# Will this change to a Trainium2 kernel pass its check?

The kernel runs 3 model parts in a row (fastc, vitl, phimoe) on the 8 cores of one Trainium2 chip. It is written with Tile and Bass and kept as a source tree under src/, which a build step joins into one file. The check builds it, runs it in the instruction-level simulator with the race detector on, and compares the outputs with a reference. The source before the change passes.

## The change

~~~diff
--- a/src/common/attention.py
+++ b/src/common/attention.py
@@ -5,6 +5,7 @@
 class Attention:
     def __init__(self, k, tag, heads, queries, keys, scale, mix, also):
         self.k, self.nc, self.f, self.also = k, k.nc, k.flags, also
+        self.dup = 2 // len(heads)
         self.heads, self.keys, self.scale, self.mix = heads, keys, scale, mix
         self.bufs = {n: k.tile(f"{tag}_{n}") for n in names_of(keys)}
         self.units = [(h, at) for at in range(0, queries, Q) for h in range(len(heads))]
@@ -59,7 +60,7 @@
             self.f.wait(self.nc.tensor, "attn_reduced", self.s_count - len(self.slots) + 1)
             for a in range(0, width, 512):
                 w = min(512, width - a)
-                mm = self.nc.tensor.matmul(slot[:, a : a + w], lhsT=q[0:D, at + qb * QB : at + qb * QB + QB], rhs=kk[0:D, start + a : start + a + w], start=True, stop=True)
+                mm = self.nc.tensor.matmul(slot[:, a : a + w], lhsT=q[:, at + qb * QB : at + qb * QB + QB], rhs=kk[:, start + a : start + a + w], start=True, stop=True)
             self.s_count = self.f.up("attn_scored", mm)
     def top(self, u, qb):
         nc, neg, part = self.nc, self.bufs["negmax"], self.bufs.get("part")
@@ -123,32 +124,35 @@
         o = self.o[:, 0 : 2 * (D + 1)].rearrange("p (b d) -> p b d", d=D + 1)
         self.f.up("attn_rec", nc.vector.reciprocal(rec[:, u % 2, :], o[:, :, D : D + 1].rearrange("p b o -> p (b o)")))
         self.f.wait(nc.vector, "attn_rec", u + 1)
-        wide = rec[:, u % 2, :].unsqueeze(2).to_broadcast([128, 2, D])
-        self.f.up("attn_norm", nc.vector.tensor_tensor(mixq[:, g % 2, :, h * D : h * D + D], o[:, :, 0:D], wide, OP.mult))
+        shape = [128, 2, self.dup, D]
+        wide = rec[:, u % 2, :].unsqueeze(2).unsqueeze(3).to_broadcast(shape)
+        out = mixq[:, g % 2, :, h * D : h * D + D * self.dup].rearrange("p b (e d) -> p b e d", d=D)
+        self.f.up("attn_norm", nc.vector.tensor_tensor(out, o[:, :, 0:D].unsqueeze(2).to_broadcast(shape), wide, OP.mult))
     def turn(self, u):
         if (u + 1) % len(self.heads):
             return
-        nc, g, w = self.nc, u // len(self.heads), D * len(self.heads)
+        nc, g = self.nc, u // len(self.heads)
         self.f.wait(nc.tensor, "attn_norm", u + 1)
         self.f.wait(nc.tensor, "attn_row", self.m_count)
+        self.f.wait(nc.tensor, "attn_evac", self.evacs)
         out = self.r[:, 256:384].bitcast(BF16)
         for qb in range(2):
-            mm = nc.tensor.transpose(out[0:w, qb * QB : qb * QB + QB], self.bufs["mixq"][:, g % 2, qb, :], self.k.tile("eye")[:])
+            mm = nc.tensor.transpose(out[:, qb * QB : qb * QB + QB], self.bufs["mixq"][:, g % 2, qb, :], self.k.tile("eye")[:])
         self.f.up("attn_turned", mm)
     def evac(self, u):
         if (u + 1) % len(self.heads):
             return
-        nc, g, w = self.nc, u // len(self.heads), D * len(self.heads)
-        self.f.wait(nc.vector, "attn_turned", g + 1)
+        nc, g = self.nc, u // len(self.heads)
+        self.f.wait(nc.scalar, "attn_turned", g + 1)
         _, at = self.units[u]
         out = self.r[:, 256:384].bitcast(BF16)
-        self.evacs = self.f.up("attn_evac", nc.vector.tensor_copy(self.mix(at), out[0:w, 0:Q]))
-def plan(tag, heads, units, keys, first, last):
+        self.evacs = self.f.up("attn_evac", nc.scalar.copy(self.mix(at), out[:, 0:Q]))
+def plan(tag, units, keys, first, last):
     shapes = dict(
         negmax=([128, 2 * units], BF16),
         part=([128, 2, 4], F32),
         prob=([128, 2, keys // 128, Q], BF16),
-        mixq=([128, 2, 2, D * heads], BF16),
+        mixq=([128, 2, 2, 2 * D], BF16),
         rec=([128, 2, 2], F32),
     )
     return [Buf(f"{tag}_{n}", *shapes[n], first, last) for n in names_of(keys)]
--- a/src/common/context.py
+++ b/src/common/context.py
@@ -1,11 +1,12 @@
 from src.common.arena import Arena
+from src.common.exchange import Exchange
 from src.common.flags import Flags
 from src.common.stream import Stream
 class Ctx:
     def __init__(self, tc, ins, outs, stack, bufs, stages):
         self.tc, self.nc, self.ins, self.outs = tc, tc.nc, ins, outs
         self.arena = Arena(tc, stack, bufs, stages)
-        self.flags, self.stream = Flags(tc), Stream(tc)
+        self.flags, self.stream, self.exchange = Flags(tc), Stream(tc), Exchange(tc)
         self.columns, self.act_set = {}, None
     def src(self, name):
         t = self.ins[name]
--- a/src/common/exchange.py
+++ b/src/common/exchange.py
@@ -1,11 +1,20 @@
+from contextlib import ExitStack
 from src.common.types import GROUPS
-def everywhere(k, out, src, pattern, tile):
-    return _broadcast(k, out, src, tile, repeat=pattern)
-def turn_over(k, out, src, pattern, tile):
-    return _broadcast(k, out, src, tile, rearrange=pattern)
-def _broadcast(k, out, src, tile, **how):
-    with k.tc.collective(replica_groups=GROUPS, shared_outs=[tile], sems=1) as cc:
-        (recv,) = cc.sems
-        inc = cc.remote_dma_broadcast_einops(out, src, remote_sem=recv, **how)
-        cc.wait_inc(recv, inc, acquire=[tile])
+class Exchange:
+    def __init__(self, tc):
+        self.tc, self.stack, self.cc, self.landing = tc, None, None, []
+    def open(self, *landing):
+        assert self.cc is None
+        self.stack, self.landing = ExitStack(), [t[:] for t in landing]
+        self.cc = self.stack.enter_context(self.tc.collective(replica_groups=GROUPS, shared_outs=self.landing, sems=1))
+    def everywhere(self, out, src, pattern):
+        return self.send([(out, src)], repeat=pattern)
+    def turn_over(self, pairs, pattern):
+        return self.send(pairs, rearrange=pattern)
+    def send(self, pairs, **how):
+        (recv,) = self.cc.sems
+        inc = sum(self.cc.remote_dma_broadcast_einops(out, src, remote_sem=recv, **how) for out, src in pairs)
+        self.cc.wait_inc(recv, inc, acquire=self.landing)
+        self.stack.close()
+        self.cc = None
 
--- a/src/common/gather.py
+++ b/src/common/gather.py
@@ -1,9 +1,7 @@
-from src.common.types import CORES, GROUPS
+from src.common.types import CORES
 def rows(k, pairs):
-    with k.tc.collective(replica_groups=GROUPS, shared_outs=[a[:] for _, a in pairs], sems=1) as cc:
-        (recv,) = cc.sems
-        inc = [cc.remote_dma_broadcast_einops(a[:], own, remote_sem=recv, repeat="R p f -> S p R f") for own, a in pairs]
-        cc.wait_inc(recv, sum(inc), acquire=[a[:] for _, a in pairs])
+    k.exchange.open(*[a for _, a in pairs])
+    k.exchange.send([(a[:], own) for own, a in pairs], repeat="R p f -> S p R f")
 def store(k, out, tile):
     k.nc.sync.dma_start(out=out.rearrange("(r p) f -> p r f", r=CORES), in_=tile[:])
 
--- a/src/fastc/attend.py
+++ b/src/fastc/attend.py
@@ -2,7 +2,6 @@
 from src.fastc import config as c
 def run(k):
     q, kk, v, nat = (k.tile(n) for n in ("q_aug", "k_aug", "v_ext", "mix_nat"))
-    k.nc.gpsimd.memset(nat[:], 0.0)
     mix = lambda at: nat[:, c.HALO + at : c.HALO + at + 256]
     Attention(k, "fa", [(q, kk, lambda b: v[:, b, :])], c.TOKENS, c.TOKENS, c.SCALE, mix, [v, nat]).run()
 
--- a/src/fastc/config.py
+++ b/src/fastc/config.py
@@ -12,15 +12,15 @@
 SCALE = 0.125
 W_F1UP = Weight("w_f1up", "fastc_w_f1up", D, HID, "cols", 4)
 W_F1DOWN = Weight("w_f1down", "fastc_w_f1down", HID, D, "rows", 4)
-W_O = Weight("w_o", "fastc_w_o", D, D, part=HEAD)
+W_O = Weight("w_o", "fastc_w_o", D, D)
 W_PW1 = Weight("w_pw1", "fastc_w_pw1", D, 2 * D)
 W_PW2 = Weight("w_pw2", "fastc_w_pw2", D, D)
 W_F2UP = Weight("w_f2up", "fastc_w_f2up", D, HID, "cols", 4)
 W_F2DOWN = Weight("w_f2down", "fastc_w_f2down", HID, D, "rows", 4)
 FFN1 = dict(tag="f1", gain="g_f1", bias="b_f1", up=W_F1UP, b_up="b_f1up", down=W_F1DOWN, b_down="b_f1down", n=WIN)
 FFN2 = dict(tag="f2", gain="g_f2", bias="b_f2", up=W_F2UP, b_up="b_f2up", down=W_F2DOWN, n=OUT)
-EARLY = [("g_f1", 4), ("b_f1", 4), ("b_f1up", 16), ("b_f1down", 4), ("g_a", 4), ("b_a", 4), ("b_qk", 1), ("b_o", 4), ("g_c", 4), ("b_c", 4), ("b_pw1", 8)]
-LATE = [("taps", 36), ("g_dw", 4), ("b_dw", 4), ("b_pw2", 4), ("g_f2", 4), ("b_f2", 4), ("b_f2up", 16)]
+EARLY = [("g_f1", 4), ("b_f1", 4), ("b_f1up", 16), ("b_f1down", 4), ("g_a", 4), ("b_a", 4), ("b_qk", 1)]
+LATE = [("b_o", 4), ("g_c", 4), ("b_c", 4), ("b_pw1", 8), ("taps", 36), ("g_dw", 4), ("b_dw", 4), ("b_pw2", 4), ("g_f2", 4), ("b_f2", 4), ("b_f2up", 16)]
 ALL8 = ("core_a", "core_b", "hbm")
 SHARDS = {
     "fastc_w_q": (None, ALL8),
--- a/src/fastc/load.py
+++ b/src/fastc/load.py
@@ -4,7 +4,7 @@
 from src.fastc import config as c
 def window(k):
     nc, x, tok = k.nc, k.src("fastc_x"), k.tile("x_tok")
-    pid = nc.sync.partition_id()
+    pid = nc.scalar.partition_id()
     b = c.FIRST_B - c.HALO
     low = nc.s_assert_within(pid * c.A - ((pid + 7) // 8) * c.HALO, 0, c.TOKENS - c.HALO)
     high = nc.s_assert_within(pid * c.B + (c.FIRST_B + c.B) - (pid // 7) * c.HALO, 0, c.TOKENS - c.HALO)
@@ -17,22 +17,22 @@
             (0, 4, 0, low),
             (84, 4, 1, high),
         )
-    ])
-def vectors(k):
+    ], nc.scalar)
+def vectors(k, group, names, engine):
     get = lambda n: [(0, 0, params.whole(k.src(f"fastc_{n}")))]
     row = lambda n, col: (0, col, k.src(f"fastc_{n}").rearrange("(o p) -> o p", o=1))
     special = {"b_qk": [row("b_q", 0), row("b_k", c.HEAD)], "taps": [(0, 0, k.src("fastc_taps").rearrange("j (c p) -> (j c) p", p=128))]}
-    for group, names in (("early", c.EARLY), ("late", c.LATE)):
-        params.load(k, group, names, {n: special[n] if n in special else get(n) for n, _ in names}, k.nc.scalar)
+    params.load(k, group, names, {n: special[n] if n in special else get(n) for n, _ in names}, engine)
 def rows(k):
     for tile, name in (("bv_row", "b_v"), ("b_row", "b_f2down"), ("g_out", "g_out"), ("b_out", "b_out")):
-        k.stream.load([k.tile(tile)], [(k.tile(tile)[:], k.src(f"fastc_{name}").partition_broadcast(128))], k.nc.scalar)
-def weights(k):
+        k.stream.load([k.tile(tile)], [(k.tile(tile)[:], k.src(f"fastc_{name}").partition_broadcast(128))])
+def early_weights(k):
     c.W_F1UP.load(k)
     c.W_F1DOWN.load(k)
     w = k.tile("w_qkv")
     parts = [(w[:, :, i * 64 : i * 64 + 64], k.src(f"fastc_w_{n}").rearrange("(c p) n -> p c n", p=128)) for i, n in enumerate("qkv")]
     k.stream.load([w], parts)
+def late_weights(k):
     for weight in (c.W_O, c.W_PW1, c.W_PW2, c.W_F2UP, c.W_F2DOWN):
         weight.load(k)
 def turn_window(k, ring):
--- a/src/fastc/mix.py
+++ b/src/fastc/mix.py
@@ -1,4 +1,3 @@
-from src.common import exchange
 from src.common.project import held_weights
 from src.common.types import OP
 from src.fastc import config as c
@@ -9,12 +8,13 @@
         cut = lambda start: nat[:, start : start + 8 * n].rearrange("p (r t) -> p r t", t=n)
         nc.vector.tensor_copy(win[:, :, at : at + n], cut(first))
         nc.vector.tensor_copy(win[:, :, at + n : at + n + h], cut(first + n)[:, :, 0:h])
-    exchange.turn_over(k, got[:], win[:], "R p S t -> S p R t", got[:])
+    pairs = [(got[0:64, 1:9, :], win[0:64, :, :]), (got[64:128, 0:8, :], win[64:128, :, :])]
+    k.exchange.turn_over(pairs, "R p S t -> S p R t")
 def project(k, x, out, ring):
     nc, got = k.nc, k.tile("mix_got")
     for m in range(c.CH):
         ps = ring.next()
-        first = held_weights(k, ps[:, 0 : c.WIN], c.W_O, lambda r: got[:, r, :], m * 128, m * 128 + 128)
+        first = held_weights(k, ps[:, 0 : c.WIN], c.W_O, lambda r: got[:, 2 * r + 1, :], m * 128, m * 128 + 128)
         m or k.stream.gate(first)
         nc.vector.scalar_tensor_tensor(out[:, m, :], ps[:, 0 : c.WIN], k.col("b_o", m), x[:, m, :], OP.add, OP.add)
 
--- a/src/fastc/plan.py
+++ b/src/fastc/plan.py
@@ -23,13 +23,13 @@
         Buf("qk", [P, 8, c.OWN], BF16, "qkv", "qkv"),
         Buf("qk_c", [P, 3, c.OWN], BF16, "qkv", "qkv"),
         Buf("qk_s", [P, 3, c.OWN], BF16, "qkv", "qkv"),
-        Buf("q_aug", [c.HEAD + 1, c.TOKENS], BF16, "qkv", "attn"),
-        Buf("k_aug", [c.HEAD + 1, c.TOKENS], BF16, "qkv", "attn"),
-        Buf("v_ext", [P, 10, c.HEAD + 1], BF16, "qkv", "attn"),
+        Buf("q_aug", [P, c.TOKENS], BF16, "f1", "attn"),
+        Buf("k_aug", [P, c.TOKENS], BF16, "f1", "attn"),
+        Buf("v_ext", [P, 10, c.HEAD + 1], BF16, "f1", "attn"),
         Buf("bv_row", [P, c.HEAD], BF16, "start", "qkv"),
-        Buf("mix_nat", [c.HEAD, 1408], BF16, "attn", "mix"),
-        Buf("mix_win", [c.HEAD, 8, c.WIN], BF16, "mix", "mix"),
-        Buf("mix_got", [c.HEAD, 8, c.WIN], BF16, "start", "mix"),
+        Buf("mix_nat", [P, 1408], BF16, "f1", "mix"),
+        Buf("mix_win", [P, 8, c.WIN], BF16, "mix", "mix"),
+        Buf("mix_got", [P, 9, c.WIN], BF16, "start", "mix"),
         Buf("h_c", wide(c.WIN), BF16, "conv", "conv"),
         Buf("gate", [P, c.WIN], F32, "conv", "conv"),
         Buf("glu", wide(c.WIN), BF16, "conv", "conv"),
@@ -46,17 +46,17 @@
         Buf("res_b", [P, c.D], F32, "leave", "leave"),
         Buf("res_a", [c.A, c.D], F32, "leave", "leave"),
         Buf("y0_b", [P, c.D], BF16, "leave", "v_mix"),
-        Buf("y0_a", [c.A, c.D], BF16, "leave", "v_in"),
-        Buf("y0_all_b", [P, 8, c.D], BF16, "v_in", "v_in"),
-        Buf("y0_all_a", [c.A, 8, c.D], BF16, "v_in", "v_in"),
+        Buf("y0_a", [c.A, c.D], BF16, "leave", "v_mix"),
+        Buf("y0_all_b", [P, 8, c.D], BF16, "leave", "v_mix"),
+        Buf("y0_all_a", [c.A, 8, c.D], BF16, "leave", "v_mix"),
         Buf("w_qkv", [P, c.CH, 192], BF16, "start", "qkv"),
     ]
     for w, last in ((c.W_F1UP, "f1"), (c.W_F1DOWN, "f1"), (c.W_O, "mix"), (c.W_PW1, "conv"), (c.W_PW2, "conv"), (c.W_F2UP, "f2"), (c.W_F2DOWN, "leave")):
-        out += weight_bufs(w, "start", last, BF16)
-    out += params.plan("early", c.EARLY, "start", "start", "conv") + params.plan("late", c.LATE, "start", "qkv", "f2")
+        out += weight_bufs(w, "start" if last == "f1" else "qkv", last, BF16)
+    out += params.plan("early", c.EARLY, "start", "start", "qkv") + params.plan("late", c.LATE, "start", "qkv", "f2")
     for tag, n, first, last in (("f1", c.WIN, "f1", "f1"), ("a", c.WIN, "qkv", "qkv"), ("c", c.WIN, "conv", "conv"), ("dw", c.OUT, "conv", "conv"), ("f2", c.OUT, "f2", "f2")):
         out += norm.plan(tag, c.CH, n, first, last)
-    out += attention.plan("fa", 1, c.TOKENS // 256, c.TOKENS, "attn", "attn")
+    out += attention.plan("fa", c.TOKENS // 256, c.TOKENS, "attn", "attn")
     for tag in ("rb", "ra"):
         out += norm.row_plan(tag, "leave", "leave")
     return out
--- a/src/fastc/qkv.py
+++ b/src/fastc/qkv.py
@@ -1,9 +1,16 @@
-from src.common import exchange, norm
+from src.common import norm
 from src.common.consts import swap_halves
 from src.common.project import held_rows, held_weights
 from src.common.types import ACT, OP, P
 from src.fastc import config as c
 CHUNKS = ((0, 3), (3, 6), (6, 8))
+def constants(k):
+    nc, q_aug, k_aug = k.nc, k.tile("q_aug"), k.tile("k_aug")
+    nc.gpsimd.memset(q_aug[c.HEAD :, :], 0.0)
+    nc.gpsimd.memset(k_aug[c.HEAD :, :], 0.0)
+    nc.gpsimd.memset(k_aug[c.HEAD : c.HEAD + 1, :], 1.0)
+    nc.gpsimd.memset(k.tile("v_ext")[:, :, c.HEAD : c.HEAD + 1], 1.0)
+    nc.gpsimd.memset(k.tile("mix_nat")[:], 0.0)
 def spread(k, x, bank):
     nc, own, al = k.nc, k.tile("h_own"), k.tile("h_all")
     cen, rstd = norm.feature_norm(k, "a", x, bank, k.tile("mean512"))
@@ -12,14 +19,12 @@
         nc.vector.tensor_tensor(own[:, :, at : at + n], cen[:, :, src : src + n], r, OP.mult)
     for i in range(c.CH):
         nc.vector.tensor_scalar(own[:, i, :], own[:, i, :], k.col("g_a", i), k.col("b_a", i), OP.mult, OP.add)
-    exchange.everywhere(k, al[:], own[:], "R p c t -> S p R c t", al[:])
+    k.exchange.everywhere(al[:], own[:], "R p c t -> S p R c t")
 def project(k, ring):
     nc, al, w = k.nc, k.tile("h_all"), k.tile("w_qkv")
     qk, qc, qs, table, swap = (k.tile(n) for n in ("qk", "qk_c", "qk_s", "cos_t", "swap"))
     q_aug, k_aug, v = k.tile("q_aug"), k.tile("k_aug"), k.tile("v_ext")
     swap_halves(k, swap, 32)
-    nc.gpsimd.memset(k_aug[c.HEAD : c.HEAD + 1, :], 1.0)
-    nc.gpsimd.memset(v[:, :, c.HEAD : c.HEAD + 1], 1.0)
     for lo, hi in CHUNKS:
         n = (hi - lo) * c.OWN
         view = lambda ps: ps[:, 0:n].rearrange("p (r t) -> p r t", t=c.OWN)
--- a/src/fastc/rope.py
+++ b/src/fastc/rope.py
@@ -3,7 +3,7 @@
 def load(k):
     nat = k.tile("cos_n")
     copies = [(nat[:, i, :, :], k.src(f"fastc_{n}").rearrange("(b p) d -> p b d", p=128)) for i, n in enumerate(("cos", "sin"))]
-    k.stream.load([nat], copies, k.nc.scalar)
+    k.stream.load([nat], copies)
 def make(k, ring):
     nc, nat, rep, table = k.nc, k.tile("cos_n"), k.tile("cos_r"), k.tile("cos_t")
     for g in range(4):
--- a/src/phimoe/leave.py
+++ b/src/phimoe/leave.py
@@ -1,4 +1,3 @@
-from src.common import exchange
 from src.common.types import F32, OP
 from src.phimoe import config as c
 def project(k, ring):
@@ -11,7 +10,8 @@
 def finish(k):
     nc, got, x, y = k.nc, k.tile("p_all"), k.tile("p_x")[:, 7, :], k.tile("y2")
     parts = nc.dram_tensor("p_parts", [8, c.OWN, c.D], F32)
-    exchange.everywhere(k, parts[:, :, :], k.tile("p_part")[:], "R p f -> S R p f", parts[:, :, :])
+    k.exchange.open(parts[:, :, :])
+    k.exchange.everywhere(parts[:, :, :], k.tile("p_part")[:], "R p f -> S R p f")
     for s in range(2):
         src = parts[:, :, :].rearrange("(h s) b n -> s b h n", s=2)[s]
         nc.sync.dma_start(got[s * c.OWN : s * c.OWN + c.OWN, :, :], src)
--- a/src/phimoe/plan.py
+++ b/src/phimoe/plan.py
@@ -10,7 +10,7 @@
         Buf("p_turn", [P, P], BF16, "v_leave", "p_in"),
         Buf("p_swap", [P, P], BF16, "v_leave", "v_leave"),
         Buf("p_mask", [c.ROWS, c.OWN], F32, "v_leave", "p_attn"),
-        Buf("p_x", [c.SEQS, 8, c.HALF], BF16, "v_leave", "p_out"),
+        Buf("p_x", [c.SEQS, 8, c.HALF], BF16, "v_down", "p_out"),
         Buf("p_xn", [c.SEQS, c.HALF], BF16, "p_in", "p_in"),
         Buf("p_pick32", [c.SEQS, c.OWN], F32, "v_up", "v_leave"),
         Buf("p_pick", [c.SEQS, c.OWN], BF16, "v_leave", "p_in"),
--- a/src/schedule.py
+++ b/src/schedule.py
@@ -40,15 +40,18 @@
     ar = k.arena
     low, high, one = Ring(ar, [0, 1, 2, 3]), Ring(ar, [4, 5, 6, 7]), Ring(ar, [7])
     f_load.window(k)
-    f_load.vectors(k)
+    f_load.vectors(k, "early", f_config.EARLY, k.nc.scalar)
+    f_load.early_weights(k)
+    f_rope.load(k)
     f_load.rows(k)
-    f_rope.load(k)
+    f_load.vectors(k, "late", f_config.LATE, k.nc.sync)
     f_conv.edges(k)
-    f_load.weights(k)
     consts.make(k)
     f_load.turn_window(k, low)
     turn(k, "early", low)
     ar.enter("f1")
+    k.exchange.open(k.tile("h_all"))
+    f_qkv.constants(k)
     hid = f_ffn.hidden(k, k.tile("x0"), f_config.FFN1, high, low, 2)
     f_ffn.down(k, k.tile("x0"), k.tile("x1"), f_config.FFN1, hid, high)
     ar.enter("qkv")
@@ -58,7 +61,9 @@
     f_conv.diagonals(k)
     f_qkv.project(k, low)
     ar.enter("attn")
+    f_load.late_weights(k)
     v_load.first(k)
+    k.exchange.open(k.tile("mix_got"))
     f_attend.run(k)
     ar.enter("mix")
     f_mix.send(k)
@@ -73,6 +78,8 @@
     ar.enter("f2")
     hid = f_ffn.hidden(k, k.tile("x3"), f_config.FFN2, high, low, 3)
     ar.enter("leave")
+    k.exchange.open(k.tile("vx_all"))
+    v_qkv.constants(k)
     f_leave.finish(k, k.tile("x3"), hid, high)
 def vitl(k):
     ar = k.arena
@@ -85,6 +92,7 @@
     v_qkv.project(k, low)
     ar.enter("v_attn")
     v_load.third(k)
+    k.exchange.open(k.tile("v_got"))
     v_attend.run(k)
     ar.enter("v_mix")
     v_mix.send(k)
--- a/src/vitl/mix.py
+++ b/src/vitl/mix.py
@@ -1,10 +1,10 @@
-from src.common import exchange, norm
+from src.common import norm
 from src.common.project import held_rows
 from src.common.types import BF16, OP
 from src.vitl import config as c
 def send(k):
     got = k.tile("v_got")
-    exchange.turn_over(k, got[:], k.tile("v_mix")[:], "R p (S t) -> S p R t", got[:])
+    k.exchange.turn_over([(got[:], k.tile("v_mix")[:])], "R p (S t) -> S p R t")
 def residual(k):
     res, y0 = k.tile("v_res"), k.tile("y0_b")
     for i in range(2):
--- a/src/vitl/plan.py
+++ b/src/vitl/plan.py
@@ -14,10 +14,10 @@
         Buf("vb_v", [P, P], F32, "mix", "v_in"),
         Buf("vx_n", [P, c.HALF], BF16, "v_in", "v_in"),
         Buf("vx_own", [P, c.IN, c.OWN], BF16, "v_in", "v_in"),
-        Buf("vx_all", [P, 8, c.IN, c.OWN], BF16, "v_in", "v_in"),
-        Buf("v_ext2", [P, 8, 2, c.HEAD + 1], BF16, "v_in", "v_attn"),
+        Buf("vx_all", [P, 8, c.IN, c.OWN], BF16, "leave", "v_in"),
+        Buf("v_ext2", [P, 8, 2, c.HEAD + 1], BF16, "leave", "v_attn"),
         Buf("v_mix", [P, c.TOKENS], BF16, "v_attn", "v_mix"),
-        Buf("v_got", [P, 8, c.OWN], BF16, "v_attn", "v_mix"),
+        Buf("v_got", [P, 8, c.OWN], BF16, "v_in", "v_mix"),
         Buf("v_res", [P, c.D], F32, "v_in", "v_down"),
         Buf("vo_row", [P, c.D], BF16, "attn", "v_mix"),
         Buf("vd_row", [P, c.D], BF16, "attn", "v_mix"),
@@ -25,12 +25,12 @@
         Buf("v_h", [P, c.CH, c.OWN], BF16, "v_mix", "v_up"),
         Buf("v_bup", [P, 32], F32, "v_up", "v_up"),
         Buf("v_hid", [P, 32, c.OWN], BF16, "v_up", "v_down"),
-        Buf("y1", [P, c.D], BF16, "v_down", "p_in"),
-        Buf("y1_all", [P, 8, c.D], BF16, "p_in", "p_in"),
+        Buf("y1", [P, c.D], BF16, "v_down", "p_out"),
+        Buf("y1_all", [P, 8, c.D], BF16, "v_down", "p_out"),
     ]
-    out += attention.plan("va", 2, 2 * c.TOKENS // 256, c.TOKENS, "v_attn", "v_attn")
+    out += attention.plan("va", 2 * c.TOKENS // 256, c.TOKENS, "v_attn", "v_attn")
     for h in range(2):
-        out += [Buf(f"v_q{h}", [c.HEAD + 1, c.TOKENS], BF16, "v_in", "v_attn"), Buf(f"v_k{h}", [c.HEAD + 1, c.TOKENS], BF16, "v_in", "v_attn")]
+        out += [Buf(f"v_{n}{h}", [P, c.TOKENS], BF16, "leave", "v_attn") for n in "qk"]
     out += weight_bufs(c.W_O, "attn", "v_mix", BF16)
     out += weight_bufs(c.W_UP, ["attn"] * 3 + ["conv"] * 5, "v_up", BF16)
     out += weight_bufs(c.W_DOWN, ["conv"] * 3 + ["v_attn"] * 5, "v_down", BF16)
--- a/src/vitl/qkv.py
+++ b/src/vitl/qkv.py
@@ -1,7 +1,14 @@
-from src.common import exchange, norm
+from src.common import norm
 from src.common.project import held_rows, held_weights
 from src.common.types import ACT, BF16, OP, P
 from src.vitl import config as c
+def constants(k):
+    nc = k.nc
+    nc.gpsimd.memset(k.tile("v_ext2")[:, :, :, c.HEAD : c.HEAD + 1], 1.0)
+    for h in range(2):
+        nc.gpsimd.memset(k.tile(f"v_q{h}")[c.HEAD :, :], 0.0)
+        nc.gpsimd.memset(k.tile(f"v_k{h}")[c.HEAD :, :], 0.0)
+        nc.gpsimd.memset(k.tile(f"v_k{h}")[c.HEAD : c.HEAD + 1, :], 1.0)
 def spread(k, ring):
     nc, xn, own, al = k.nc, k.tile("vx_n"), k.tile("vx_own"), k.tile("vx_all")
     y0 = k.tile("y0_b")
@@ -10,13 +17,10 @@
     for j in range(c.IN):
         nc.tensor.transpose(ps[:, j * 128 : j * 128 + 128], xn[:, j * 128 : j * 128 + 128], k.tile("eye")[:])
     nc.vector.tensor_copy(own[:].rearrange("p c t -> p (c t)"), ps[:, 0:512])
-    exchange.everywhere(k, al[:], own[:], "R p c t -> S p R c t", al[:])
+    k.exchange.everywhere(al[:], own[:], "R p c t -> S p R c t")
 def project(k, ring):
     nc, al, w, v = k.nc, k.tile("vx_all"), k.tile("vw_qkv"), k.tile("v_ext2")
     bias = k.tile("vb_qk")
-    for h in range(2):
-        nc.gpsimd.memset(v[:, :, h, c.HEAD : c.HEAD + 1], 1.0)
-        nc.gpsimd.memset(k.tile(f"v_k{h}")[c.HEAD : c.HEAD + 1, :], 1.0)
     for half in range(2):
         tokens = slice(half * 512, half * 512 + 512)
         for i, name in enumerate("qk"):
~~~

## Review

The change moves waits, tile lifetimes, collectives and DMA queues across three models. How does src/common/arena.py place a tile, and what happens to tiles when a stage is entered?

~~~text
$ cat -n src/common/arena.py | sed -n '1,66p'
1	from typing import NamedTuple
2	from src.common.types import F32, P, PSUM, width_of
3	SBUF_BYTES = 206 * 1024
4	BANK_BYTES = 2048
5	BANKS = 8
6	class Buf(NamedTuple):
7	    name: str
8	    shape: list
9	    dtype: object
10	    first: str
11	    last: str
12	    @property
13	    def nbytes(self):
14	        cells = 1
15	        for n in self.shape[1:]:
16	            cells *= n
17	        return -(-cells * width_of(self.dtype) // 32) * 32
18	def weight_bufs(w, first, last, dtype):
19	    each = lambda s, i: s if isinstance(s, str) else s[i]
20	    return [Buf(f"{w.name}{i}", w.shape(), dtype, each(first, i), each(last, i)) for i in range(w.pieces)]
21	def layout(bufs, stages):
22	    at = {s: i for i, s in enumerate(stages)}
23	    placed, where = [], {}
24	    order = sorted(bufs, key=lambda b: -b.nbytes * (1 + at[b.last] - at[b.first]))
25	    for b in order:
26	        lo, hi = at[b.first], at[b.last]
27	        assert lo <= hi, b
28	        busy = sorted((o, o + n) for o, n, f, l in placed if f <= hi and lo <= l)
29	        off = 0
30	        for start, end in busy:
31	            if off + b.nbytes <= start:
32	                break
33	            off = max(off, end)
34	        assert off + b.nbytes <= SBUF_BYTES, f"no room for {b.name}: {off} + {b.nbytes}"
35	        assert b.name not in where, b.name
36	        placed.append((off, b.nbytes, lo, hi))
37	        where[b.name] = off
38	    return where
39	class Arena:
40	    def __init__(self, tc, stack, bufs, stages):
41	        self.bufs = {b.name: b for b in bufs}
42	        self.where = layout(bufs, stages)
43	        self.sbuf = stack.enter_context(tc.tile_pool(name="arena", bufs=1))
44	        self.psum = stack.enter_context(tc.tile_pool(name="banks", bufs=1, space=PSUM))
45	        self.live, self.order, self.now = {}, list(stages), 0
46	    def enter(self, stage):
47	        assert self.order.index(stage) >= self.now, stage
48	        self.now = self.order.index(stage)
49	    def tile(self, name):
50	        b = self.bufs[name]
51	        span = self.order.index(b.first), self.order.index(b.last)
52	        assert span[0] <= self.now <= span[1], f"{name} used in stage {self.order[self.now]}, planned {b.first} to {b.last}"
53	        if name not in self.live:
54	            self.live[name] = self.sbuf.tile(b.shape, b.dtype, name=name, tag=name, offset=self.where[name])
55	        return self.live[name]
56	    def banks(self, first, count=1, dtype=F32):
57	        cols = count * BANK_BYTES // width_of(dtype)
58	        tag = f"bank{first}x{count}{dtype}"
59	        return self.psum.tile([P, cols], dtype, name=tag.replace(".", "_"), tag=tag, offset=first * BANK_BYTES)
60	class Ring:
61	    def __init__(self, arena, firsts, width=1):
62	        self.arena, self.firsts, self.width, self.turn = arena, list(firsts), width, 0
63	    def next(self, dtype=F32):
64	        first = self.firsts[self.turn % len(self.firsts)]
65	        self.turn += 1
66	        return self.arena.banks(first, self.width, dtype)
~~~

The diff moves waits and the evac in src/common/attention.py. What do its waits, flags and the evac and turn order look like before the change?

~~~text
$ cat -n src/common/attention.py | sed -n '1,80p'
1	from src.common.arena import Buf
2	from src.common.types import ACT, AX, BF16, F32, OP
3	D, Q, QB = 64, 256, 128
4	NAMES = ["attn_" + n for n in ("scored", "reduced", "topped", "rowed", "row", "keyed", "exp", "mixed", "rec", "norm", "turned", "evac")]
5	class Attention:
6	    def __init__(self, k, tag, heads, queries, keys, scale, mix, also):
7	        self.k, self.nc, self.f, self.also = k, k.nc, k.flags, also
8	        self.heads, self.keys, self.scale, self.mix = heads, keys, scale, mix
9	        self.bufs = {n: k.tile(f"{tag}_{n}") for n in names_of(keys)}
10	        self.units = [(h, at) for at in range(0, queries, Q) for h in range(len(heads))]
11	        self.n_t = keys // 256
12	        one = keys % 1024 != 0
13	        self.pieces = [(a, min(512, keys - a)) for a in range(0, keys, 512)] if one else [(0, keys)]
14	        banks = [k.arena.banks(b, 1) for b in range(4)] if one else [k.arena.banks(b, 2) for b in (0, 2)]
15	        self.slots, self.t_ring = banks, [k.arena.banks(b) for b in (4, 5)]
16	        self.o, self.r = k.arena.banks(6), k.arena.banks(7)
17	        self.s_count = self.d_count = self.m_count = self.tr_count = self.evacs = 0
18	    def run(self):
19	        n, f = len(self.units), self.f
20	        f.enter(NAMES)
21	        done = {}
22	        with self.k.tc.tile_critical(name="attention", done=done):
23	            for s in range(-2, n + 3):
24	                self.step(s, n)
25	            tiles = [t for h in self.heads for t in h[:2]] + [*self.bufs.values(), *self.also]
26	            tiles += [self.k.tile("eye"), *self.slots, *self.t_ring, self.o, self.r]
27	            f.close(done, "attn_evac", tiles)
28	    def step(self, s, n):
29	        has = lambda u: 0 <= u < n
30	        t = lambda j: self.t(s, j) if has(s) else None
31	        if has(s + 2):
32	            self.scores(s + 2, 0)
33	        t(0)
34	        t(1)
35	        if has(s - 2):
36	            self.norm(s - 2)
37	            self.turn(s - 2)
38	        if has(s + 2):
39	            self.top(s + 2, 0)
40	        if has(s - 1):
41	            self.values(s - 1, 0)
42	        for j in range(2, self.n_t - 1):
43	            t(j)
44	        if has(s - 2):
45	            self.evac(s - 2)
46	        if has(s + 2):
47	            self.scores(s + 2, 1)
48	            self.top(s + 2, 1)
49	        if has(s + 1):
50	            self.row(s + 1)
51	        t(self.n_t - 1)
52	        if has(s - 1):
53	            self.values(s - 1, 1)
54	    def scores(self, u, qb):
55	        h, at = self.units[u]
56	        q, kk, _ = self.heads[h]
57	        for start, width in self.pieces:
58	            slot = self.slots[self.s_count % len(self.slots)]
59	            self.f.wait(self.nc.tensor, "attn_reduced", self.s_count - len(self.slots) + 1)
60	            for a in range(0, width, 512):
61	                w = min(512, width - a)
62	                mm = self.nc.tensor.matmul(slot[:, a : a + w], lhsT=q[0:D, at + qb * QB : at + qb * QB + QB], rhs=kk[0:D, start + a : start + a + w], start=True, stop=True)
63	            self.s_count = self.f.up("attn_scored", mm)
64	    def top(self, u, qb):
65	        nc, neg, part = self.nc, self.bufs["negmax"], self.bufs.get("part")
66	        col = neg[:, 2 * u + qb : 2 * u + qb + 1]
67	        many = len(self.pieces) > 1
68	        for i, (_, width) in enumerate(self.pieces):
69	            slot = self.slots[self.d_count % len(self.slots)]
70	            self.f.wait(nc.vector, "attn_scored", self.d_count + 1)
71	            out = part[:, qb, i : i + 1] if many else col
72	            red = nc.vector.tensor_reduce(out, slot[:, 0:width], AX.X, OP.max, negate=not many)
73	            self.d_count = self.f.up("attn_reduced", red)
74	        if many:
75	            self.f.wait(nc.vector, "attn_reduced", self.d_count)
76	            red = nc.vector.tensor_reduce(col, part[:, qb, 0 : len(self.pieces)], AX.X, OP.max, negate=True)
77	            self.f.up("attn_topped", red)
78	    def row(self, u):
79	        nc, (h, at) = self.nc, self.units[u]
80	        q = self.heads[h][0]
~~~

arena.py lines 21 to 38 place a tile by bytes times stage span, and enter() at line 46 waits for nothing. attention.py lines 18 to 27 hold all units in one critical. How do row, t, values, norm, turn and evac wait on the flags?

~~~text
$ cat -n src/common/attention.py | sed -n '78,156p'
78	    def row(self, u):
79	        nc, (h, at) = self.nc, self.units[u]
80	        q = self.heads[h][0]
81	        if len(self.pieces) > 1:
82	            self.f.wait(nc.tensor, "attn_topped", 2 * u + 2)
83	        else:
84	            self.f.wait(nc.tensor, "attn_reduced", 2 * u + 2)
85	        self.f.wait(nc.tensor, "attn_evac", self.evacs)
86	        for qb in range(2):
87	            neg = self.bufs["negmax"][:, 2 * u + qb : 2 * u + qb + 1]
88	            mm = nc.tensor.matmul(self.r[0:1, qb * QB : qb * QB + QB], lhsT=neg, rhs=self.k.tile("eye")[:], start=True, stop=True)
89	        self.m_count = self.f.up("attn_rowed", mm)
90	        self.f.wait(nc.scalar, "attn_rowed", u + 1)
91	        self.f.up("attn_row", nc.scalar.copy(q[D : D + 1, at : at + Q], self.r[0:1, 0:Q]))
92	    def t(self, u, j):
93	        nc, (h, at) = self.nc, self.units[u]
94	        q, kk, _ = self.heads[h]
95	        count = u * self.n_t + j
96	        bank, prob = self.t_ring[count % 2], self.bufs["prob"]
97	        self.f.wait(nc.tensor, "attn_row", u + 1)
98	        self.f.wait(nc.tensor, "attn_exp", count - 1)
99	        for i in range(2):
100	            b = 2 * j + i
101	            mm = nc.tensor.matmul(bank[:, i * Q : i * Q + Q], lhsT=kk[:, b * 128 : b * 128 + 128], rhs=q[:, at : at + Q], start=True, stop=True)
102	        self.f.up("attn_keyed", mm)
103	        self.f.wait(nc.scalar, "attn_keyed", count + 1)
104	        self.f.wait(nc.scalar, "attn_mixed", 2 * (u - 1))
105	        out = prob[:, u % 2, 2 * j : 2 * j + 2, :]
106	        act = nc.scalar.activation(out, bank[:].rearrange("p (b q) -> p b q", q=Q), ACT.Exp, scale=self.scale)
107	        self.f.up("attn_exp", act)
108	    def values(self, u, qb):
109	        nc, (h, _) = self.nc, self.units[u]
110	        v, prob, blocks = self.heads[h][2], self.bufs["prob"], self.keys // 128
111	        self.f.wait(nc.tensor, "attn_exp", (u + 1) * self.n_t)
112	        self.f.wait(nc.tensor, "attn_norm", u)
113	        out = self.o[:, qb * (D + 1) : (qb + 1) * (D + 1)]
114	        for b in range(blocks):
115	            mm = nc.tensor.matmul(out, lhsT=prob[:, u % 2, b, qb * QB : qb * QB + QB], rhs=v(b), start=b == 0, stop=b == blocks - 1)
116	        self.f.up("attn_mixed", mm)
117	    def norm(self, u):
118	        nc, (h, _) = self.nc, self.units[u]
119	        g = u // len(self.heads)
120	        rec, mixq = self.bufs["rec"], self.bufs["mixq"]
121	        self.f.wait(nc.vector, "attn_mixed", 2 * u + 2)
122	        self.f.wait(nc.vector, "attn_turned", g - 1)
123	        o = self.o[:, 0 : 2 * (D + 1)].rearrange("p (b d) -> p b d", d=D + 1)
124	        self.f.up("attn_rec", nc.vector.reciprocal(rec[:, u % 2, :], o[:, :, D : D + 1].rearrange("p b o -> p (b o)")))
125	        self.f.wait(nc.vector, "attn_rec", u + 1)
126	        wide = rec[:, u % 2, :].unsqueeze(2).to_broadcast([128, 2, D])
127	        self.f.up("attn_norm", nc.vector.tensor_tensor(mixq[:, g % 2, :, h * D : h * D + D], o[:, :, 0:D], wide, OP.mult))
128	    def turn(self, u):
129	        if (u + 1) % len(self.heads):
130	            return
131	        nc, g, w = self.nc, u // len(self.heads), D * len(self.heads)
132	        self.f.wait(nc.tensor, "attn_norm", u + 1)
133	        self.f.wait(nc.tensor, "attn_row", self.m_count)
134	        out = self.r[:, 256:384].bitcast(BF16)
135	        for qb in range(2):
136	            mm = nc.tensor.transpose(out[0:w, qb * QB : qb * QB + QB], self.bufs["mixq"][:, g % 2, qb, :], self.k.tile("eye")[:])
137	        self.f.up("attn_turned", mm)
138	    def evac(self, u):
139	        if (u + 1) % len(self.heads):
140	            return
141	        nc, g, w = self.nc, u // len(self.heads), D * len(self.heads)
142	        self.f.wait(nc.vector, "attn_turned", g + 1)
143	        _, at = self.units[u]
144	        out = self.r[:, 256:384].bitcast(BF16)
145	        self.evacs = self.f.up("attn_evac", nc.vector.tensor_copy(self.mix(at), out[0:w, 0:Q]))
146	def plan(tag, heads, units, keys, first, last):
147	    shapes = dict(
148	        negmax=([128, 2 * units], BF16),
149	        part=([128, 2, 4], F32),
150	        prob=([128, 2, keys // 128, Q], BF16),
151	        mixq=([128, 2, 2, D * heads], BF16),
152	        rec=([128, 2, 2], F32),
153	    )
154	    return [Buf(f"{tag}_{n}", *shapes[n], first, last) for n in names_of(keys)]
155	def names_of(keys):
156	    return ["negmax", "prob", "mixq", "rec"] + ["part"] * (keys % 1024 != 0)
~~~

The arena lines showed that tiles are allocated at first use in program order. What is the order of calls and stages in src/schedule.py, into which the change inserts its open and constants calls?

~~~text
$ cat -n src/schedule.py | sed -n '1,80p'
1	from contextlib import ExitStack
2	from src.common import consts
3	from src.common.arena import Ring
4	from src.common.context import Ctx
5	from src.common.params import turn
6	from src.common.tables import LOGS, SILU, switch
7	from src.fastc import attend as f_attend
8	from src.fastc import config as f_config
9	from src.fastc import conv as f_conv
10	from src.fastc import ffn as f_ffn
11	from src.fastc import leave as f_leave
12	from src.fastc import load as f_load
13	from src.fastc import mix as f_mix
14	from src.fastc import plan as f_plan
15	from src.fastc import qkv as f_qkv
16	from src.fastc import rope as f_rope
17	from src.phimoe import attend as p_attend
18	from src.phimoe import leave as p_leave
19	from src.phimoe import load as p_load
20	from src.phimoe import plan as p_plan
21	from src.phimoe import prepare as p_prepare
22	from src.phimoe import qkv as p_qkv
23	from src.vitl import attend as v_attend
24	from src.vitl import fold as v_fold
25	from src.vitl import leave as v_leave
26	from src.vitl import load as v_load
27	from src.vitl import mix as v_mix
28	from src.vitl import mlp as v_mlp
29	from src.vitl import plan as v_plan
30	from src.vitl import qkv as v_qkv
31	STAGES = ["start", "f1", "qkv", "attn", "mix", "conv", "f2", "leave", "v_in", "v_attn", "v_mix", "v_up", "v_down", "v_leave", "p_in", "p_attn", "p_out"]
32	def run(tc, ins, outs):
33	    with ExitStack() as stack:
34	        bufs = consts.plan("start", "p_out") + f_plan.bufs() + v_plan.bufs() + p_plan.bufs()
35	        k = Ctx(tc, ins, outs, stack, bufs, STAGES)
36	        fastc(k)
37	        vitl(k)
38	        phimoe(k)
39	def fastc(k):
40	    ar = k.arena
41	    low, high, one = Ring(ar, [0, 1, 2, 3]), Ring(ar, [4, 5, 6, 7]), Ring(ar, [7])
42	    f_load.window(k)
43	    f_load.vectors(k)
44	    f_load.rows(k)
45	    f_rope.load(k)
46	    f_conv.edges(k)
47	    f_load.weights(k)
48	    consts.make(k)
49	    f_load.turn_window(k, low)
50	    turn(k, "early", low)
51	    ar.enter("f1")
52	    hid = f_ffn.hidden(k, k.tile("x0"), f_config.FFN1, high, low, 2)
53	    f_ffn.down(k, k.tile("x0"), k.tile("x1"), f_config.FFN1, hid, high)
54	    ar.enter("qkv")
55	    f_qkv.spread(k, k.tile("x1"), high)
56	    turn(k, "late", low)
57	    f_rope.make(k, low)
58	    f_conv.diagonals(k)
59	    f_qkv.project(k, low)
60	    ar.enter("attn")
61	    v_load.first(k)
62	    f_attend.run(k)
63	    ar.enter("mix")
64	    f_mix.send(k)
65	    turn(k, "vitl", low)
66	    v_fold.run(k, high)
67	    f_mix.project(k, k.tile("x1"), k.tile("x2"), low)
68	    ar.enter("conv")
69	    f_conv.gated(k, k.tile("x2"), high, low)
70	    v_load.second(k)
71	    f_conv.taps(k, low)
72	    f_conv.project(k, k.tile("x2"), k.tile("x3"), high, low)
73	    ar.enter("f2")
74	    hid = f_ffn.hidden(k, k.tile("x3"), f_config.FFN2, high, low, 3)
75	    ar.enter("leave")
76	    f_leave.finish(k, k.tile("x3"), hid, high)
77	def vitl(k):
78	    ar = k.arena
79	    low, high, wide = Ring(ar, [0, 1, 2, 3]), Ring(ar, [4, 5, 6, 7]), Ring(ar, [6, 7])
80	    ar.enter("v_in")
~~~

The arena lines showed stage spans deciding what may share bytes. What is the order of calls and stages in the last third of src/schedule.py, for the vitl and phimoe parts?

~~~text
$ cat -n src/schedule.py | sed -n '80,119p'
80	    ar.enter("v_in")
81	    switch(k, LOGS)
82	    v_qkv.spread(k, low)
83	    f_leave.send(k)
84	    v_mix.residual(k)
85	    v_qkv.project(k, low)
86	    ar.enter("v_attn")
87	    v_load.third(k)
88	    v_attend.run(k)
89	    ar.enter("v_mix")
90	    v_mix.send(k)
91	    v_mix.project(k, low)
92	    v_mix.normed(k, high)
93	    ar.enter("v_up")
94	    p_load.run(k)
95	    switch(k, SILU)
96	    v_mlp.up(k, low)
97	    ar.enter("v_down")
98	    switch(k, LOGS)
99	    v_mlp.down(k, wide)
100	    ar.enter("v_leave")
101	    v_leave.next_layer(k)
102	def phimoe(k):
103	    ar = k.arena
104	    low, high = Ring(ar, [0, 1, 2, 3]), Ring(ar, [4, 5, 6, 7])
105	    turn(k, "phimoe", low)
106	    p_prepare.keys(k, high)
107	    p_prepare.rotation(k)
108	    p_prepare.mask(k)
109	    ar.enter("p_in")
110	    v_leave.send(k)
111	    p_qkv.normed(k, low)
112	    p_qkv.project(k, low)
113	    ar.enter("p_attn")
114	    p_attend.scores(k, low)
115	    p_attend.softmax(k)
116	    p_attend.mix(k, low)
117	    ar.enter("p_out")
118	    p_leave.project(k, high)
119	    p_leave.finish(k)
~~~

schedule.py line 51 enters f1 and line 75 enters leave, where the change opens h_all and vx_all early. Does h_all's span in src/fastc/plan.py begin at f1 or before, and which spans do its neighbours have?

~~~text
$ cat -n src/fastc/plan.py | sed -n '1,62p'
1	from src.common import attention, norm, params
2	from src.common.arena import Buf, weight_bufs
3	from src.common.types import BF16, F32, P
4	from src.fastc import config as c
5	def bufs():
6	    wide = lambda n: [P, c.CH, n]
7	    out = [
8	        Buf("x_tok", [c.HALF, 2, c.D], BF16, "start", "start"),
9	        Buf("x0", wide(c.WIN), F32, "start", "f1"),
10	        Buf("xh", wide(c.WIN), F32, "f1", "f1"),
11	        Buf("x1", wide(c.WIN), F32, "f1", "mix"),
12	        Buf("x2", wide(c.WIN), F32, "mix", "conv"),
13	        Buf("x3", wide(c.OUT), F32, "conv", "leave"),
14	        Buf("h_f1", wide(c.WIN), BF16, "f1", "f1"),
15	        Buf("hid_f1", [P, c.HID // P, c.WIN], BF16, "f1", "f1"),
16	        Buf("h_own", wide(c.OWN), BF16, "qkv", "qkv"),
17	        Buf("h_all", [P, 8, c.CH, c.OWN], BF16, "start", "qkv"),
18	        Buf("h_a", [P, c.CH, c.FIRST_B], BF16, "qkv", "qkv"),
19	        Buf("cos_n", [P, 2, 10, 32], BF16, "start", "qkv"),
20	        Buf("cos_r", [P, 2, 10, 4, 32], BF16, "qkv", "qkv"),
21	        Buf("cos_t", [P, 2, 8, c.OWN], BF16, "qkv", "qkv"),
22	        Buf("swap", [P, P], BF16, "qkv", "qkv"),
23	        Buf("qk", [P, 8, c.OWN], BF16, "qkv", "qkv"),
24	        Buf("qk_c", [P, 3, c.OWN], BF16, "qkv", "qkv"),
25	        Buf("qk_s", [P, 3, c.OWN], BF16, "qkv", "qkv"),
26	        Buf("q_aug", [c.HEAD + 1, c.TOKENS], BF16, "qkv", "attn"),
27	        Buf("k_aug", [c.HEAD + 1, c.TOKENS], BF16, "qkv", "attn"),
28	        Buf("v_ext", [P, 10, c.HEAD + 1], BF16, "qkv", "attn"),
29	        Buf("bv_row", [P, c.HEAD], BF16, "start", "qkv"),
30	        Buf("mix_nat", [c.HEAD, 1408], BF16, "attn", "mix"),
31	        Buf("mix_win", [c.HEAD, 8, c.WIN], BF16, "mix", "mix"),
32	        Buf("mix_got", [c.HEAD, 8, c.WIN], BF16, "start", "mix"),
33	        Buf("h_c", wide(c.WIN), BF16, "conv", "conv"),
34	        Buf("gate", [P, c.WIN], F32, "conv", "conv"),
35	        Buf("glu", wide(c.WIN), BF16, "conv", "conv"),
36	        Buf("edge", [P, 2], F32, "start", "conv"),
37	        Buf("tap_diag", [P, c.TAPS * c.CH, P], BF16, "qkv", "conv"),
38	        Buf("conv", wide(c.OUT), F32, "conv", "conv"),
39	        Buf("act", wide(c.OUT), BF16, "conv", "conv"),
40	        Buf("h_f2", wide(c.OUT), BF16, "f2", "f2"),
41	        Buf("hid_f2", [P, c.HID // P, c.OUT], BF16, "f2", "leave"),
42	        Buf("half_b", [P, c.CH], F32, "f1", "conv"),
43	        Buf("b_row", [P, c.D], BF16, "start", "leave"),
44	        Buf("g_out", [P, c.D], BF16, "start", "leave"),
45	        Buf("b_out", [P, c.D], BF16, "start", "leave"),
46	        Buf("res_b", [P, c.D], F32, "leave", "leave"),
47	        Buf("res_a", [c.A, c.D], F32, "leave", "leave"),
48	        Buf("y0_b", [P, c.D], BF16, "leave", "v_mix"),
49	        Buf("y0_a", [c.A, c.D], BF16, "leave", "v_in"),
50	        Buf("y0_all_b", [P, 8, c.D], BF16, "v_in", "v_in"),
51	        Buf("y0_all_a", [c.A, 8, c.D], BF16, "v_in", "v_in"),
52	        Buf("w_qkv", [P, c.CH, 192], BF16, "start", "qkv"),
53	    ]
54	    for w, last in ((c.W_F1UP, "f1"), (c.W_F1DOWN, "f1"), (c.W_O, "mix"), (c.W_PW1, "conv"), (c.W_PW2, "conv"), (c.W_F2UP, "f2"), (c.W_F2DOWN, "leave")):
55	        out += weight_bufs(w, "start", last, BF16)
56	    out += params.plan("early", c.EARLY, "start", "start", "conv") + params.plan("late", c.LATE, "start", "qkv", "f2")
57	    for tag, n, first, last in (("f1", c.WIN, "f1", "f1"), ("a", c.WIN, "qkv", "qkv"), ("c", c.WIN, "conv", "conv"), ("dw", c.OUT, "conv", "conv"), ("f2", c.OUT, "f2", "f2")):
58	        out += norm.plan(tag, c.CH, n, first, last)
59	    out += attention.plan("fa", 1, c.TOKENS // 256, c.TOKENS, "attn", "attn")
60	    for tag in ("rb", "ra"):
61	        out += norm.row_plan(tag, "leave", "leave")
62	    return out
~~~

The change holds a collective open across criticals. Where in lib/concourse are tile_critical, the collective and the broadcast defined?

~~~text
$ grep -rnE 'def (tile_critical|collective|remote_dma_broadcast_einops|wait_inc|add_manual_dep|partition_id|s_assert_within)|class .*Collective' lib/concourse
(library or docs, not printed)
~~~

The search in lib/ pointed to tile.py lines 603, 727, 952, 2027 and 2266 for the collective; h_all's span starts at start (plan line 17). What does tile.py line 2266 onward emit when a collective is opened?

~~~text
$ cat -n lib/concourse/tile.py | sed -n '2266,2345p'
(library or docs, not printed)
~~~

The diff shows src/common/exchange.py and gather.py as users of the collective. How do the patterns in src/fastc/mix.py lines 1 to 19 feed it before the change?

~~~text
$ cat -n src/fastc/mix.py | sed -n '1,19p'
1	from src.common import exchange
2	from src.common.project import held_weights
3	from src.common.types import OP
4	from src.fastc import config as c
5	def send(k):
6	    nc, nat, win, got = k.nc, k.tile("mix_nat"), k.tile("mix_win"), k.tile("mix_got")
7	    h = 2 * c.HALO
8	    for at, first, n in ((0, 0, c.A), (c.WIN_A, c.FIRST_B, c.B)):
9	        cut = lambda start: nat[:, start : start + 8 * n].rearrange("p (r t) -> p r t", t=n)
10	        nc.vector.tensor_copy(win[:, :, at : at + n], cut(first))
11	        nc.vector.tensor_copy(win[:, :, at + n : at + n + h], cut(first + n)[:, :, 0:h])
12	    exchange.turn_over(k, got[:], win[:], "R p S t -> S p R t", got[:])
13	def project(k, x, out, ring):
14	    nc, got = k.nc, k.tile("mix_got")
15	    for m in range(c.CH):
16	        ps = ring.next()
17	        first = held_weights(k, ps[:, 0 : c.WIN], c.W_O, lambda r: got[:, r, :], m * 128, m * 128 + 128)
18	        m or k.stream.gate(first)
19	        nc.vector.scalar_tensor_tensor(out[:, m, :], ps[:, 0 : c.WIN], k.col("b_o", m), x[:, m, :], OP.add, OP.add)
~~~

mix.py lines 9 to 12 and the diff pair landing slot R plus 1 with the lower half, and tile.py line 2284 refuses nested collectives. The hazards are landing bytes shared while open, q_aug row 64 and evac on scalar. What does tile.py say after line 2345?

~~~text
$ cat -n lib/concourse/tile.py | sed -n '2345,2424p'
(library or docs, not printed)
~~~

fastc/plan.py lines 8 to 61 give the fastc spans. What spans does src/vitl/plan.py add to the stages leave to v_down?

~~~text
$ cat -n src/vitl/plan.py | sed -n '1,39p'
1	from src.common import attention, norm, params
2	from src.common.arena import Buf, weight_bufs
3	from src.common.types import BF16, F32, P
4	from src.vitl import config as c
5	def bufs():
6	    out = [
7	        Buf("vw_raw", [P, c.CH, 384], BF16, "attn", "mix"),
8	        Buf("vw_half", [P, 384], F32, "mix", "mix"),
9	        Buf("vw_qkv", [P, c.IN, 384], BF16, "mix", "v_in"),
10	        Buf("vb_col", [P, c.CH], BF16, "mix", "mix"),
11	        Buf("vb_wide", [P, c.CH, P], BF16, "mix", "mix"),
12	        Buf("vb_qk", [P, 2], F32, "mix", "v_in"),
13	        Buf("vb_row", [P, P], BF16, "attn", "mix"),
14	        Buf("vb_v", [P, P], F32, "mix", "v_in"),
15	        Buf("vx_n", [P, c.HALF], BF16, "v_in", "v_in"),
16	        Buf("vx_own", [P, c.IN, c.OWN], BF16, "v_in", "v_in"),
17	        Buf("vx_all", [P, 8, c.IN, c.OWN], BF16, "v_in", "v_in"),
18	        Buf("v_ext2", [P, 8, 2, c.HEAD + 1], BF16, "v_in", "v_attn"),
19	        Buf("v_mix", [P, c.TOKENS], BF16, "v_attn", "v_mix"),
20	        Buf("v_got", [P, 8, c.OWN], BF16, "v_attn", "v_mix"),
21	        Buf("v_res", [P, c.D], F32, "v_in", "v_down"),
22	        Buf("vo_row", [P, c.D], BF16, "attn", "v_mix"),
23	        Buf("vd_row", [P, c.D], BF16, "attn", "v_mix"),
24	        Buf("v_hn", [P, c.D], BF16, "v_mix", "v_mix"),
25	        Buf("v_h", [P, c.CH, c.OWN], BF16, "v_mix", "v_up"),
26	        Buf("v_bup", [P, 32], F32, "v_up", "v_up"),
27	        Buf("v_hid", [P, 32, c.OWN], BF16, "v_up", "v_down"),
28	        Buf("y1", [P, c.D], BF16, "v_down", "p_in"),
29	        Buf("y1_all", [P, 8, c.D], BF16, "p_in", "p_in"),
30	    ]
31	    out += attention.plan("va", 2, 2 * c.TOKENS // 256, c.TOKENS, "v_attn", "v_attn")
32	    for h in range(2):
33	        out += [Buf(f"v_q{h}", [c.HEAD + 1, c.TOKENS], BF16, "v_in", "v_attn"), Buf(f"v_k{h}", [c.HEAD + 1, c.TOKENS], BF16, "v_in", "v_attn")]
34	    out += weight_bufs(c.W_O, "attn", "v_mix", BF16)
35	    out += weight_bufs(c.W_UP, ["attn"] * 3 + ["conv"] * 5, "v_up", BF16)
36	    out += weight_bufs(c.W_DOWN, ["conv"] * 3 + ["v_attn"] * 5, "v_down", BF16)
37	    out += params.plan("vitl", c.VECTORS, "attn", "mix", "v_up")
38	    out += norm.row_plan("v0", "v_in", "v_in") + norm.row_plan("v1", "v_mix", "v_mix")
39	    return out
~~~

fastc/plan.py lines 26 to 27 showed q_aug with HEAD plus 1 rows. Which rows and engines write q_aug, k_aug and v_ext in src/fastc/qkv.py, next to the memsets that the change moves to f1?

~~~text
$ cat -n src/fastc/qkv.py | sed -n '1,50p'
1	from src.common import exchange, norm
2	from src.common.consts import swap_halves
3	from src.common.project import held_rows, held_weights
4	from src.common.types import ACT, OP, P
5	from src.fastc import config as c
6	CHUNKS = ((0, 3), (3, 6), (6, 8))
7	def spread(k, x, bank):
8	    nc, own, al = k.nc, k.tile("h_own"), k.tile("h_all")
9	    cen, rstd = norm.feature_norm(k, "a", x, bank, k.tile("mean512"))
10	    for at, src, n in ((0, c.HALO, c.A), (c.A, c.WIN_A + c.HALO, c.B)):
11	        r = rstd[:, src : src + n].unsqueeze(1).to_broadcast([P, c.CH, n])
12	        nc.vector.tensor_tensor(own[:, :, at : at + n], cen[:, :, src : src + n], r, OP.mult)
13	    for i in range(c.CH):
14	        nc.vector.tensor_scalar(own[:, i, :], own[:, i, :], k.col("g_a", i), k.col("b_a", i), OP.mult, OP.add)
15	    exchange.everywhere(k, al[:], own[:], "R p c t -> S p R c t", al[:])
16	def project(k, ring):
17	    nc, al, w = k.nc, k.tile("h_all"), k.tile("w_qkv")
18	    qk, qc, qs, table, swap = (k.tile(n) for n in ("qk", "qk_c", "qk_s", "cos_t", "swap"))
19	    q_aug, k_aug, v = k.tile("q_aug"), k.tile("k_aug"), k.tile("v_ext")
20	    swap_halves(k, swap, 32)
21	    nc.gpsimd.memset(k_aug[c.HEAD : c.HEAD + 1, :], 1.0)
22	    nc.gpsimd.memset(v[:, :, c.HEAD : c.HEAD + 1], 1.0)
23	    for lo, hi in CHUNKS:
24	        n = (hi - lo) * c.OWN
25	        view = lambda ps: ps[:, 0:n].rearrange("p (r t) -> p r t", t=c.OWN)
26	        ps = ring.next()
27	        first = held_weights(k, view(ps), w, lambda j: al[:, lo:hi, j, :], 0, 128)
28	        lo or k.stream.gate(first)
29	        nc.scalar.activation(qk[:, lo:hi, :], view(ps), ACT.Identity, bias=k.col("b_qk"))
30	        turned = ring.next()
31	        nc.tensor.matmul(view(turned), lhsT=swap[:], rhs=qk[:, lo:hi, :], start=True, stop=True)
32	        cut = lambda t: t[:, 0 : hi - lo, :]
33	        nc.vector.tensor_tensor(cut(qc), qk[:, lo:hi, :], table[:, 0, lo:hi, :], OP.mult)
34	        nc.vector.tensor_tensor(cut(qs), view(turned), table[:, 1, lo:hi, :], OP.mult)
35	        for at, out in ((0, q_aug), (c.HEAD, k_aug)):
36	            a, b = (t[at : at + c.HEAD, 0 : hi - lo, :] for t in (qc, qs))
37	            for start, n_tok, own in ((0, c.A, slice(0, c.A)), (c.FIRST_B, c.B, slice(c.A, c.OWN))):
38	                dst = out[0 : c.HEAD, start + n_tok * lo : start + n_tok * hi].rearrange("p (r t) -> p r t", t=n_tok)
39	                nc.vector.tensor_tensor(dst, a[:, :, own], b[:, :, own], OP.add)
40	    h_a = k.tile("h_a")
41	    for j in range(c.CH):
42	        nc.vector.tensor_copy(h_a[:, j, :].rearrange("p (r t) -> p r t", t=c.A), al[:, :, j, 0 : c.A])
43	    bias = k.tile("bv_row")[:].unsqueeze(1).to_broadcast([P, 5, c.HEAD])
44	    for b0 in (0, 5):
45	        ps = ring.next()
46	        for b in range(b0, b0 + 5):
47	            at = (b - b0) * c.HEAD
48	            tokens = lambda j: h_a[:, j, b * 128 : b * 128 + 128] if b < 2 else al[:, b - 2, j, c.A :]
49	            held_rows(k, ps[:, at : at + c.HEAD], tokens, lambda j: w[:, j, 128:], c.CH)
50	        nc.vector.tensor_tensor(v[:, b0 : b0 + 5, 0 : c.HEAD], ps[:, 0 : 5 * c.HEAD].rearrange("p (b d) -> p b d", d=c.HEAD), bias, OP.add)
~~~

fastc/qkv.py lines 35 to 39 write rows 0 to 63 on vector. The assert at tile.py line 2284 bars opening a collective inside an open one, and each opened exchange closes before the next opens in schedule.py. Unread: the row writes of v_q and v_k in vitl/qkv.py. What does the check say?

## Verdict

1. The change opens collectives early, pads q and k to 128 rows, doubles the single-head output for a 128-row W_O, moves evac to scalar and delays weights.
2. Evac: turn(u) formerly followed the previous evac through vector order and norm. The new attn_evac wait in turn replaces that; row has one at line 85. norm keeps its own attn_turned wait (line 122). In step(), evac precedes row on scalar and needs a turn already issued, so no cycle shows.
3. Padding: fastc qkv lines 35 to 39 write rows 0 to 63; row() writes row 64 after that unit's scores (lines 82 to 91). Zero times one adds nothing.
4. Landing: the spans of h_all, mix_got, vx_all and v_got begin at or before their opening stage, so layout() lines 28 to 33 keep other tiles off. The opens do not nest.
5. mix_got[2r+1] holds source 2r in the lower half and 2r+1 in the upper, matching W_O chunk r; unwritten halves of slots 0 and 8 stay unread. Both increments are summed.
6. Weightiest is step 2, closed. Open: the v_q and v_k row writes in vitl, and the verb's half-partition limits; likely harmless.

Forecast: passes.

## The check

~~~text
tile_stack_fastc_vitl_phimoe.py: 41 modules, 1381 lines
Relative error of output 0 in the simulator: 3.958e-03
Relative error of output 1 in the simulator: 4.674e-03
Relative error of output 2 in the simulator: 5.657e-03
1 passed
~~~

## What the pass rests on

The check passed with relative errors of 3.958e-03, 4.674e-03 and 5.657e-03. The new attn_evac wait in turn() is the candidate guard, because evac now runs on scalar. How do row, turn, norm and evac stand after the change?

~~~text
$ cat -n src/common/attention.py | sed -n '79,149p'
79	    def row(self, u):
80	        nc, (h, at) = self.nc, self.units[u]
81	        q = self.heads[h][0]
82	        if len(self.pieces) > 1:
83	            self.f.wait(nc.tensor, "attn_topped", 2 * u + 2)
84	        else:
85	            self.f.wait(nc.tensor, "attn_reduced", 2 * u + 2)
86	        self.f.wait(nc.tensor, "attn_evac", self.evacs)
87	        for qb in range(2):
88	            neg = self.bufs["negmax"][:, 2 * u + qb : 2 * u + qb + 1]
89	            mm = nc.tensor.matmul(self.r[0:1, qb * QB : qb * QB + QB], lhsT=neg, rhs=self.k.tile("eye")[:], start=True, stop=True)
90	        self.m_count = self.f.up("attn_rowed", mm)
91	        self.f.wait(nc.scalar, "attn_rowed", u + 1)
92	        self.f.up("attn_row", nc.scalar.copy(q[D : D + 1, at : at + Q], self.r[0:1, 0:Q]))
93	    def t(self, u, j):
94	        nc, (h, at) = self.nc, self.units[u]
95	        q, kk, _ = self.heads[h]
96	        count = u * self.n_t + j
97	        bank, prob = self.t_ring[count % 2], self.bufs["prob"]
98	        self.f.wait(nc.tensor, "attn_row", u + 1)
99	        self.f.wait(nc.tensor, "attn_exp", count - 1)
100	        for i in range(2):
101	            b = 2 * j + i
102	            mm = nc.tensor.matmul(bank[:, i * Q : i * Q + Q], lhsT=kk[:, b * 128 : b * 128 + 128], rhs=q[:, at : at + Q], start=True, stop=True)
103	        self.f.up("attn_keyed", mm)
104	        self.f.wait(nc.scalar, "attn_keyed", count + 1)
105	        self.f.wait(nc.scalar, "attn_mixed", 2 * (u - 1))
106	        out = prob[:, u % 2, 2 * j : 2 * j + 2, :]
107	        act = nc.scalar.activation(out, bank[:].rearrange("p (b q) -> p b q", q=Q), ACT.Exp, scale=self.scale)
108	        self.f.up("attn_exp", act)
109	    def values(self, u, qb):
110	        nc, (h, _) = self.nc, self.units[u]
111	        v, prob, blocks = self.heads[h][2], self.bufs["prob"], self.keys // 128
112	        self.f.wait(nc.tensor, "attn_exp", (u + 1) * self.n_t)
113	        self.f.wait(nc.tensor, "attn_norm", u)
114	        out = self.o[:, qb * (D + 1) : (qb + 1) * (D + 1)]
115	        for b in range(blocks):
116	            mm = nc.tensor.matmul(out, lhsT=prob[:, u % 2, b, qb * QB : qb * QB + QB], rhs=v(b), start=b == 0, stop=b == blocks - 1)
117	        self.f.up("attn_mixed", mm)
118	    def norm(self, u):
119	        nc, (h, _) = self.nc, self.units[u]
120	        g = u // len(self.heads)
121	        rec, mixq = self.bufs["rec"], self.bufs["mixq"]
122	        self.f.wait(nc.vector, "attn_mixed", 2 * u + 2)
123	        self.f.wait(nc.vector, "attn_turned", g - 1)
124	        o = self.o[:, 0 : 2 * (D + 1)].rearrange("p (b d) -> p b d", d=D + 1)
125	        self.f.up("attn_rec", nc.vector.reciprocal(rec[:, u % 2, :], o[:, :, D : D + 1].rearrange("p b o -> p (b o)")))
126	        self.f.wait(nc.vector, "attn_rec", u + 1)
127	        shape = [128, 2, self.dup, D]
128	        wide = rec[:, u % 2, :].unsqueeze(2).unsqueeze(3).to_broadcast(shape)
129	        out = mixq[:, g % 2, :, h * D : h * D + D * self.dup].rearrange("p b (e d) -> p b e d", d=D)
130	        self.f.up("attn_norm", nc.vector.tensor_tensor(out, o[:, :, 0:D].unsqueeze(2).to_broadcast(shape), wide, OP.mult))
131	    def turn(self, u):
132	        if (u + 1) % len(self.heads):
133	            return
134	        nc, g = self.nc, u // len(self.heads)
135	        self.f.wait(nc.tensor, "attn_norm", u + 1)
136	        self.f.wait(nc.tensor, "attn_row", self.m_count)
137	        self.f.wait(nc.tensor, "attn_evac", self.evacs)
138	        out = self.r[:, 256:384].bitcast(BF16)
139	        for qb in range(2):
140	            mm = nc.tensor.transpose(out[:, qb * QB : qb * QB + QB], self.bufs["mixq"][:, g % 2, qb, :], self.k.tile("eye")[:])
141	        self.f.up("attn_turned", mm)
142	    def evac(self, u):
143	        if (u + 1) % len(self.heads):
144	            return
145	        nc, g = self.nc, u // len(self.heads)
146	        self.f.wait(nc.scalar, "attn_turned", g + 1)
147	        _, at = self.units[u]
148	        out = self.r[:, 256:384].bitcast(BF16)
149	        self.evacs = self.f.up("attn_evac", nc.scalar.copy(self.mix(at), out[:, 0:Q]))
~~~

The pass leaves open whether the detector judges by recorded order or by simulated time, which decides if a missing wait is reported. Where do lib/concourse files describe RaceCondition and its rule?

~~~text
$ grep -rnE 'RaceCondition|class .*Race|happens.before|vector clock' lib/concourse
(library or docs, not printed)
~~~

The grep pointed to race_detector.pyi lines 41 to 54 for error kinds and line 112 for the detector, but gave no rule. Does that stub tell recorded order from simulated time, and PsumBankConflict from a plain RaceCondition?

~~~text
$ cat -n lib/concourse/race_detector.pyi | sed -n '38,117p'
(library or docs, not printed)
~~~

One of the two cases of the stub's PsumBankConflict is a pair of accesses by two engines to the same bank and the same quadrant of 32 partitions that no order ties together, so recorded order likely decides. Lines 137 and 149 show the tensor wait and the scalar read. With 1280 tokens there are 5 units; does the wait at line 137 alone order the last turns?

The wait on attn_evac in turn(), line 137, keeps the tensor transposes into bank 7, self.r[:, 256:384], behind the scalar copy that evac() makes from the same bytes. Before the change vector order ran evac ahead of the next norm, whose flag turn awaits. Now row() gives such an order only while has(s + 1) holds. For units 3 and 4 of fastc no row follows evac(2) and evac(3), so without line 137 turn(3) can overwrite what evac(2) still reads, and the race detector should report tensor against scalar.

~~~diff
--- a/src/common/attention.py
+++ b/src/common/attention.py
@@ -134,7 +134,6 @@
         nc, g = self.nc, u // len(self.heads)
         self.f.wait(nc.tensor, "attn_norm", u + 1)
         self.f.wait(nc.tensor, "attn_row", self.m_count)
-        self.f.wait(nc.tensor, "attn_evac", self.evacs)
         out = self.r[:, 256:384].bitcast(BF16)
         for qb in range(2):
             mm = nc.tensor.transpose(out[:, qb * QB : qb * QB + QB], self.bufs["mixq"][:, g % 2, qb, :], self.k.tile("eye")[:])
~~~

Likely a data race: the race detector should report a RaceCondition or PsumBankConflict on bank 7 in the fastc attention, between a transpose of turn() on the tensor engine and the copy of evac() on the scalar engine.

~~~text
tile_stack_fastc_vitl_phimoe.py: 41 modules, 1380 lines
E   concourse.bass_interp.WorkerRaceCondition: Worker process crashed during simulation: 1 (exit code 1), 2 (exit code 1), 3 (exit code 1), 4 (exit code 1), 5 (exit code 1), 6 (exit code 1), 7 (exit code 1), 8 (exit code 1)
E   Worker 1 raised bass_rust.PsumBankConflict: PSUM bank conflict (core 0): PE WRITE(bank7x1dt_float32_872) and the earlier Activation READ(bank7x1dt_float32_872) both use PSUM bank 7, partitions 0-31, and nothing orders them: the earlier instruction is Activation instruction #76 and engine PE is only synchronized with Activation instructions through #74. Two engines may not access one 2048-byte PSUM bank within the same 32-partition quadrant at the same time, reads included and whether or not their bytes overlap (here partitions 0-127 on Activation and 0-127 on PE): the bank is one single-ported RAM per partition and the hardware does not arbitrate. On trn2 the NEFF runs to completion and NRT reports TRAINIUM_NC_ERROR_TYPE_PSUM_COLLISION (NRT_EXEC_COMPLETED_WITH_ERR, code 1004), a colliding read can return corrupted data and a colliding Activation or DVE write is mostly dropped; measured for every pairing of a PE write, an Activation read or write and a DVE read or write in one block, clean across quadrants and across banks. Order the two with a semaphore wait, or put them on diffe
E   Prior Instruction I-1261 : ACT TensorCopy wait:S[attn_turned]>=3 out=[dt.bfloat16@mix_nat_308_set+516:[[1408, 128], [1, 256]]] in=[dt.bfloat16@bank7x1dt_float32_872_set+512:[[1024, 128], [1, 256]]]  update:S[attn_evac]++1 layer=timed_kernel
E   Current Instruction I-1283 :  PE Matmult wait:S[attn_norm]>=4 out=[dt.bfloat16@bank7x1dt_float32_872_set+512:[[1024, 128], [1, 128]]] in=[dt.bfloat16@eye_273_set:[[128, 128], [1, 128]], dt.bfloat16@fa_mixq_862_set+256:[[512, 128], [1, 128]]] start_tensor_calc=True stop_tensor_calc=True is_transpose=True tile_size=(128, 128) tile_position=(0, 0)  layer=timed_kernel
E   Prior READ AP: PhysicalAccessPattern(ap=[[1024, 128], [1, 256]], offset=512, dtype=dt.bfloat16, dynamic_ap_info=None, memref='bank7x1dt_float32_872', memsetref='bank7x1dt_float32_872_set', shape_register=None, bass_ap=None)
E   Current WRITE AP: PhysicalAccessPattern(ap=[[1024, 128], [1, 128]], offset=512, dtype=dt.bfloat16, dynamic_ap_info=None, memref='bank7x1dt_float32_872', memsetref='bank7x1dt_float32_872_set', shape_register=None, bass_ap=None)
E   Prior Instruction Traceback:
E     File "test_sim_stack_fastc_vitl_phimoe.py", line 1161, in test_tile_stack_fastc_vitl_phimoe
E       _rtest()
E     File "test_sim_stack_fastc_vitl_phimoe.py", line 867, in test_tile_stack_fastc_vitl_phimoe
E       _ret = tile_stack_fastc_vitl_phimoe_kernel(tc, ins, outs)
E     File "src/main.py:8, in tile_stack_fastc_vitl_phimoe_kernel
E       schedule__run(tc, ins, outs)
E     File "src/schedule.py:36, in schedule__run
E       schedule__fastc(k)
E     File "src/schedule.py:67, in schedule__fastc
E       fastc_attend__run(k)
E     File "src/fastc/attend.py:6, in fastc_attend__run
E       common_attention__Attention(k, "fa", [(q, kk, lambda b: v[:, b, :])], fastc_config__TOKENS, fastc_config__TOKENS, fastc_config__SCALE, mix, [v, nat]).run()
E     File "src/common/attention.py:25, in run
E       self.step(s, n)
E     File "src/common/attention.py:46, in step
E       self.evac(s - 2)
E     File "src/common/attention.py:148, in evac
E       self.evacs = self.f.up("attn_evac", nc.scalar.copy(self.mix(at), out[:, 0:common_attention__Q]))
E   Current Instruction Traceback:
E     File "test_sim_stack_fastc_vitl_phimoe.py", line 1161, in test_tile_stack_fastc_vitl_phimoe
E       _rtest()
E     File "test_sim_stack_fastc_vitl_phimoe.py", line 867, in test_tile_stack_fastc_vitl_phimoe
E       _ret = tile_stack_fastc_vitl_phimoe_kernel(tc, ins, outs)
E     File "src/main.py:8, in tile_stack_fastc_vitl_phimoe_kernel
E       schedule__run(tc, ins, outs)
E     File "src/schedule.py:36, in schedule__run
E       schedule__fastc(k)
E     File "src/schedule.py:67, in schedule__fastc
E       fastc_attend__run(k)
E     File "src/fastc/attend.py:6, in fastc_attend__run
E       common_attention__Attention(k, "fa", [(q, kk, lambda b: v[:, b, :])], fastc_config__TOKENS, fastc_config__TOKENS, fastc_config__SCALE, mix, [v, nat]).run()
E     File "src/common/attention.py:25, in run
E       self.step(s, n)
...
E       self.turn(s - 2)
E     File "src/common/attention.py:139, in turn
E       mm = nc.tensor.transpose(out[:, qb * common_attention__QB : qb * common_attention__QB + common_attention__QB], self.bufs["mixq"][:, g % 2, qb, :], self.k.tile("eye")[:])
E   (The other workers' errors are in this exception's `raised`, and on stderr.)
1 failed
~~~

## Why

In src/common/attention.py, evac() now copies from bank 7 on the scalar engine, and turn() waits on attn_evac before transposing into the same bytes. With that wait alone removed, the run reported PsumBankConflict in fastc: the transpose waiting for attn_norm at 4 was not ordered behind the scalar copy waiting for attn_turned at 3. The attn_evac wait in row() did not cover this pair, since step() calls row(s + 1) only while has(s + 1) holds. The runs do not isolate the early collectives, padded rows, moved loads or tile spans.

Here the transposes into bank 7 held where an order placed them behind the preceding evac copy, through vector order and attn_norm before the change or through attn_evac after it, and a transpose with neither failed.

Read before the verdict: src/common/arena.py:1-66, src/common/attention.py:1-80, src/common/attention.py:78-156, src/schedule.py:1-80, src/schedule.py:80-119, src/fastc/plan.py:1-62, lib/concourse/tile.py:2266-2345, src/fastc/mix.py:1-19, lib/concourse/tile.py:2345-2424, src/vitl/plan.py:1-39, src/fastc/qkv.py:1-50.
